# Will this change to a Trainium2 kernel pass its check?

The kernel runs 3 model parts in a row (ditl, mixerb, mamba370) on the 8 cores of one Trainium2 chip. It is written with Tile and Bass and kept as a source tree under src/, which a build step joins into one file. The check builds it, runs it in the instruction-level simulator with the race detector on, and compares the outputs with a reference. The source before the change passes.

## The change

~~~diff
--- a/src/common/mlp.py
+++ b/src/common/mlp.py
@@ -37,7 +37,7 @@
             src = out[:, 0 : len(tiles) * N].rearrange("p (f r t) -> p f r t", f=len(tiles), r=8)
             part, first = parts[tiles[0] // 4], tiles[0] % 4
             dst = part[:, :, first : first + len(tiles), :].rearrange("p r f t -> p f r t")
-            lane = (dve, act)[i % 2]
+            lane = (dve, act)[bank % 2]
             lane.after(ready)
             m_copy = lane.up(nc.vector.tensor_copy(dst, src) if lane is dve else nc.scalar.copy(dst, src))
             sec.free(m_copy, part)
--- a/src/ditl/ffn.py
+++ b/src/ditl/ffn.py
@@ -13,7 +13,7 @@
         _up(prog, sec, half)
 def down(prog, half, step):
     with prog.section(f"ffn_down_{half}{step}") as sec:
-        _down(prog, sec, half, None, DOWN[2 * step : 2 * step + 2])
+        _down(prog, sec, half, None, DOWN[step : step + 1])
 def _up(prog, sec, half):
     sb, h2, hid, root = prog.sb, prog.sb("h2_all_" + half), prog.sb("hid_" + half), prog.sb("root_all_" + half)
     idle.table(prog, "gelu")
--- a/src/ditl/loads.py
+++ b/src/ditl/loads.py
@@ -22,7 +22,7 @@
     parts = [(mod[:, i : i + 1024], w[:, 2048 + i : 3072 + i]) for i in range(0, 4096, 1024)]
     down = ins["ditl_w_down"]
     mats = [matrix(sb(n), ins["ditl_" + n][:, :], run=1024) for n in ("w_o", "w_up")]
-    return [(mod, parts)] + mats + [matrix(sb("w_dn_0"), down[0:256, :])], [matrix(sb("w_dn_1"), down[256:512, :], run=1024)]
+    return [(mod, parts)] + mats + [matrix(sb(f"w_dn_{i}"), down[256 * i : 256 * i + 256, :]) for i in range(2)]
 def sliced(prog):
     sb, ins, pid = prog.sb, prog.ins, prog.rank["pool"]
     own = [(sb("xo")[32 * i : 32 * i + 32, :], ins["ditl_x"][bass.ds(pid * 32 + 256 * i, 32), :]) for i in range(2)]
--- a/src/mamba370/config.py
+++ b/src/mamba370/config.py
@@ -11,6 +11,6 @@
 DT_BIAS, A_LOG, SKIP = 0, 4, 8
 ENTER_BANK, DT_BANK, TALL, RUN = 0, 2, 16, 32
 U_BANKS, GATE_BANK, DECAY_BANKS, CONV_BANKS = (3, 4, 3, 4), 7, (5, 6), (0, 1)
-LINK_BANK, TURN_BANK, MIX_BANKS = 6, 4, (7, 2)
-OUT, SS_BANK, SUM_BANKS = ((0, (0, 1)), (1, (2, 3)), (5, (4, 5)), (3, (6, 7))), 4, (2, 3)
+LINK_BANK, TURN_BANK, MIX_BANKS = 3, 4, (7, 2)
+OUT, SS_BANK, SUM_BANKS = ((0, (0, 1)), (1, (2, 3)), (6, (4, 5)), (5, (6, 7))), 4, (2, 3)
 
--- a/src/mamba370/plan.py
+++ b/src/mamba370/plan.py
@@ -11,8 +11,8 @@
             decay.mask(prog, h)
         idle.keep_warm(prog, sec, GATE_BANK, 5)
         proj.dt(prog, sec)
+        proj.gate(prog, 0)
         m_tall = norm.tall(prog, sec)
-        proj.gate(prog, 0)
         gates = proj.gate(prog, 1)
         softplus = decay.exponent(prog, sec, m_tall)
         m_dt, m_a = decay.dt(prog, softplus)
--- a/src/mixerb/fold.py
+++ b/src/mixerb/fold.py
@@ -13,7 +13,7 @@
                 inst = nc.tensor.matmul(shift[:, m : m + 1], w[:, ft, m * 128 : (m + 1) * 128], bias16[:, ft : ft + 1], start=ft == 0, stop=ft == FT - 1)
         dve.after(pe.up(inst))
         if block == 0:
-            idle.keep_warm(prog, sec, WARM_BANK, 3)
+            idle.keep_warm(prog, sec, WARM_BANK, 5)
         for ft in range(FT):
             gain = col[:, G_C[block] + ft : G_C[block] + ft + 1]
             m = dve.up(nc.vector.tensor_scalar(w[:, ft, :], w[:, ft, :], gain, None, ALU.mult))
--- a/src/schedule.py
+++ b/src/schedule.py
@@ -36,14 +36,16 @@
         fold.scale(prog, 0)
         fold.add_up(prog, 0)
         mixer.mix(prog, 0, sb("y0_all_b"))
+        ffn.down(prog, "a", 0)
         mixer_sums.begin(prog, 0, sb("y0_b")[:, 0:6, :])
+        gains.spread(prog, 1)
+        ffn.down(prog, "a", 1)
         mamba_setup.diagonals(prog)
-        gains.spread(prog, 1)
-        ffn.down(prog, "a", 0)
         mixer.add(prog, 0, "x2", sb("x2_own"))
         load_last(prog)
         fold.scale(prog, 1)
-        ffn.down(prog, "a", 1)
+        for step in (2, 3):
+            ffn.down(prog, "a", step)
         fold.add_up(prog, 1)
         exchange.let_pass("x2_all")
         exchange.scatter_parts("part_a")
@@ -64,7 +66,7 @@
         exchange.settle("sp", ["w_in", "w_om", "cd1", "cu1", "td1", "vec_b"])
         mamba.finish(prog)
 def load_ditl(prog):
-    prog.stream.run("loads_ditl", ditl_loads.rest(prog)[0], after=prog.sb("mod_all_a"))
+    prog.stream.run("loads_ditl", ditl_loads.rest(prog), after=prog.sb("mod_all_a"))
 def load_own(prog):
     vec = prog.sb("vec_b")
     prog.read_rank("pool")
@@ -73,7 +75,7 @@
 def load_down(prog):
     vec = prog.sb("vec_b")
     vectors = vector_rows(vec, mixerb_loads.vectors(prog.ins)) + mamba_loads.vectors(prog, vec)
-    loads = ditl_loads.rest(prog)[1] + [(vec, vectors)] + mixerb_loads.rows(prog) + mixerb_loads.block(prog, 0, run=1024)[0:3]
+    loads = [(vec, vectors)] + mixerb_loads.rows(prog) + mixerb_loads.block(prog, 0, run=1024)[0:3]
     prog.stream.run("loads_down", loads, after=prog.sb("h2_all_b"))
 def load_later(prog):
     loads = mixerb_loads.block(prog, 0)[3:] + mamba_loads.heads(prog) + mixerb_loads.block(prog, 1)[0:3]
~~~

## Review

The diff moves calls in src/mamba370/plan.py (proj.gate before norm.tall) and changes LINK_BANK and OUT in src/mamba370/config.py. This look opens plan.py whole: in what order do the users of the banks run, and where do LINK_BANK and OUT come in?

~~~text
$ cat -n src/mamba370/plan.py | sed -n '1,70p'
1	from src.common import idle
2	from src.mamba370 import conv, decay, mixing, norm, out, proj
3	from src.mamba370.config import DECAY_BANKS, GATE_BANK, GET, HEADS, PUT, VAL
4	def share_stats(prog):
5	    norm.stats(prog)
6	    prog.exchange.gather("rms", prog.sb("rms_mine"))
7	def run(prog):
8	    sb, act, dve = prog.sb, prog.act, prog.dve
9	    with prog.section("mamba") as sec:
10	        for h in (0, 1):
11	            decay.mask(prog, h)
12	        idle.keep_warm(prog, sec, GATE_BANK, 5)
13	        proj.dt(prog, sec)
14	        m_tall = norm.tall(prog, sec)
15	        proj.gate(prog, 0)
16	        gates = proj.gate(prog, 1)
17	        softplus = decay.exponent(prog, sec, m_tall)
18	        m_dt, m_a = decay.dt(prog, softplus)
19	        u = {GET: proj.u_tile(prog, GET)}
20	        m_neg = decay.runs(prog, sec, m_a)
21	        spread = [decay.spread(prog, sec, h) for h in (0, 1)]
22	        fades = [decay.fade(prog, 0, spread[0], m_neg), decay.fade(prog, 1, spread[1])]
23	        gu = proj.scale_gates(prog, gates)
24	        ub = {GET: proj.scale_u(prog, GET, u[GET])}
25	        u[PUT] = proj.u_tile(prog, PUT)
26	        ub[PUT] = proj.scale_u(prog, PUT, u[PUT])
27	        for h, tile in ((2, GET), (3, PUT)):
28	            decay.mask(prog, h, fades[h - 2])
29	            fades.append(decay.fade(prog, h, decay.spread(prog, sec, h)))
30	            both = conv.convolve(prog, tile, ub[tile])
31	        idle.table(prog, "silu")
32	        get_put = conv.silu(prog, GET, both)
33	        for tile in (VAL, VAL + 1):
34	            u[tile] = proj.u_tile(prog, tile, ub[tile - 2])
35	            ub[tile] = proj.scale_u(prog, tile, u[tile])
36	        linked = mixing.link(prog, get_put, fades[3])
37	        for tile in (VAL, VAL + 1):
38	            both = conv.convolve(prog, tile, ub[tile])
39	        m_sg = conv.silu_gates(prog, gu)
40	        values = conv.silu(prog, VAL, both)
41	        turned = mixing.turn_values(prog, values)
42	        mixing.skips(prog, gu, m_neg)
43	        idle.keep_warm(prog, sec, DECAY_BANKS[0], 2)
44	        lf = [mixing.weights(prog, h, linked, fades[h]) for h in range(HEADS)]
45	        m_vdt = mixing.values(prog, turned, m_dt)
46	        mixed = [mixing.heads(prog, i, lf[2 * i + 1], m_vdt) for i in range(2)]
47	        gated, squares = zip(*(mixing.gate(prog, i, mixed[i], m_sg) for i in range(2)))
48	        idle.keep_warm(prog, sec, DECAY_BANKS[0], 1)
49	        out.parts(prog, sec, gated, squares)
50	        idle.table(prog, "exp")
51	        work = [sb(n) for n in ("ub", "gu", "uc", "sg", "dt_pre", "dt_low", "dt", "a", "rate", "neg_run",
52	                                "fade", "lf", "vdt", "m2", "sqm", "diag", "ident", "rms_all")]
53	        for lane in prog.lanes:
54	            sec.hold(lane, *work)
55	        for lane in (act, dve):
56	            sec.hold(lane, *prog.banks.pairs)
57	    prog.exchange.scatter_parts("partu")
58	def finish(prog):
59	    out.finish(prog)
60	    for half in ("_0", "_1"):
61	        prog.exchange.gather("y2" + half, prog.sb("y2_row" + half))
62	    out.store(prog)
~~~

plan.py showed link at line 36 before the VAL convolve at lines 37-38, and out.parts at line 49; it named neither LINK_BANK nor OUT. This grep over src/mamba370, for LINK_BANK, OUT and other bank constants, asks where they are used.

~~~text
$ grep -rnE 'LINK_BANK|TURN_BANK|MIX_BANKS|\bOUT\b|SS_BANK|SUM_BANKS|U_BANKS|GATE_BANK|DECAY_BANKS|CONV_BANKS|ENTER_BANK|DT_BANK' src/mamba370
src/mamba370/mixing.py:3:from src.mamba370.config import GET, HEADS, LINK_BANK, MIX_BANKS, PUT, T, TURN_BANK, VAL
src/mamba370/mixing.py:7:    uc, out = sb("uc"), prog.banks.f32(LINK_BANK)
src/mamba370/mixing.py:13:    uc, bank = sb("uc"), prog.banks.b16(TURN_BANK)
src/mamba370/mixing.py:23:        src = prog.banks.b16(TURN_BANK)[:, j * 256 : (j + 1) * 256].rearrange("p (h e) -> p h e", h=HEADS)
src/mamba370/mixing.py:30:    return dve.up(nc.vector.tensor_tensor(sb("lf")[:, head, :], sb("fade")[:, head, :], prog.banks.f32(LINK_BANK)[:, 0:384], ALU.mult))
src/mamba370/mixing.py:35:        nc.tensor.matmul(prog.banks.f32(MIX_BANKS[i])[:, 0:T], sb("diag")[:, 16 + i, :], sb("uc")[:, VAL + i, :], start=True, stop=True)
src/mamba370/mixing.py:38:    out, vdt, lf = prog.banks.f32(MIX_BANKS[i]), sb("vdt"), sb("lf")
src/mamba370/mixing.py:49:    m = dve.up(nc.vector.tensor_tensor(m2[:, i, :], prog.banks.f32(MIX_BANKS[i])[:, 0:T], sb("sg")[:, i, :], ALU.mult))
src/mamba370/proj.py:3:from src.mamba370.config import DT_BANK, GATE_BANK, HEADS, KT, T, U_BANKS, W_DT, W_GATE, W_U
src/mamba370/proj.py:8:    y, w, out = sb("y1_all"), sb("w_in"), prog.banks.f32(DT_BANK)
src/mamba370/proj.py:22:    return channels(prog, prog.banks.f32(U_BANKS[tile])[:, 0:T], W_U[tile])
src/mamba370/proj.py:24:    return channels(prog, prog.banks.f32(GATE_BANK)[:, i * T : (i + 1) * T], W_GATE + 128 * i)
src/mamba370/proj.py:28:    return dve.up(nc.vector.tensor_tensor(sb("ub")[:, tile, 3 : 3 + T], prog.banks.f32(U_BANKS[tile])[:, 0:T], root(prog), ALU.mult))
src/mamba370/proj.py:32:    src = prog.banks.f32(GATE_BANK)[:, 0 : 2 * T].rearrange("p (i t) -> p i t", i=2)
src/mamba370/norm.py:3:from src.mamba370.config import A_LOG, DT_BANK, ENTER_BANK, EPS, HEADS, SOURCE, TALL
src/mamba370/norm.py:9:        deviation(prog, sec, sb("rms_mine"), SOURCE, EPS, ENTER_BANK, m)
src/mamba370/norm.py:16:    out = prog.banks.f32(DT_BANK)
src/mamba370/config.py:12:ENTER_BANK, DT_BANK, TALL, RUN = 0, 2, 16, 32
src/mamba370/config.py:13:U_BANKS, GATE_BANK, DECAY_BANKS, CONV_BANKS = (3, 4, 3, 4), 7, (5, 6), (0, 1)
src/mamba370/config.py:14:LINK_BANK, TURN_BANK, MIX_BANKS = 6, 4, (7, 2)
src/mamba370/config.py:15:OUT, SS_BANK, SUM_BANKS = ((0, (0, 1)), (1, (2, 3)), (5, (4, 5)), (3, (6, 7))), 4, (2, 3)
src/mamba370/decay.py:2:from src.mamba370.config import DECAY_BANKS, DT_BANK, DT_BIAS, HEADS, RUN, TALL
src/mamba370/decay.py:6:    pre, low, src, heads = sb("dt_pre"), sb("dt_low"), prog.banks.f32(DT_BANK), sb("heads")
src/mamba370/decay.py:26:    out = prog.banks.f32(DT_BANK)[:, RUN : RUN + 2 * HEADS]
src/mamba370/decay.py:35:    out = prog.banks.f32(DECAY_BANKS[head % 2]).rearrange("p (b c) -> p b c", b=2)[:, :, 0:128]
src/mamba370/decay.py:39:    a, step, out = sb("a"), sb("steps"), prog.banks.f32(DECAY_BANKS[head % 2])
src/mamba370/decay.py:49:    src, out, neg = prog.banks.f32(DECAY_BANKS[head % 2]), sb("fade"), sb("neg_run")
src/mamba370/plan.py:3:from src.mamba370.config import DECAY_BANKS, GATE_BANK, GET, HEADS, PUT, VAL
src/mamba370/plan.py:12:        idle.keep_warm(prog, sec, GATE_BANK, 5)
src/mamba370/plan.py:43:        idle.keep_warm(prog, sec, DECAY_BANKS[0], 2)
src/mamba370/plan.py:48:        idle.keep_warm(prog, sec, DECAY_BANKS[0], 1)
src/mamba370/conv.py:2:from src.mamba370.config import CONV_BANKS, T
src/mamba370/conv.py:6:    out = prog.banks.f32(CONV_BANKS[tile // 2])[:, tile % 2 * T : (tile % 2 + 1) * T]
src/mamba370/conv.py:15:    return act.up(nc.scalar.activation(dst, prog.banks.f32(CONV_BANKS[first // 2]), ACTF.Silu))
src/mamba370/out.py:6:from src.mamba370.config import EPS, FT, OUT, OWN, SS_BANK, SUM_BANKS, T
src/mamba370/out.py:12:    both, ss = prog.both("partu"), prog.banks.f32(SS_BANK)[:, 0:T]
src/mamba370/out.py:19:    down_parts(prog, sec, rows_of(sb("w_om")), sb("m2"), both, gated, OUT, midway=sum_squares)
src/mamba370/out.py:25:    banks = [prog.banks.f32(b) for b in SUM_BANKS]
src/mamba370/out.py:39:        sec.hold(dve, y1, rst, tmp, prog.banks.pair(SUM_BANKS[0] // 2), prog.banks.pair(ROW_BANKS[1] // 2))
src/mamba370/out.py:40:        sec.hold(prog.act, sb("eps"), rst, prog.banks.pair(SUM_BANKS[0] // 2), prog.banks.pair(ROW_BANKS[0] // 2))
~~~

The grep gave every use of the constants in src/mamba370. Hazard one: LINK_BANK 3 now equals U_BANKS[0] and U_BANKS[2], read at proj.py:28. Hazard two: OUT now uses banks 6 and 5, and keep_warm at plan.py:43 and 48 uses bank 5. What does link wait on in mixing.py, and on which engine do the readers of its bank run?

~~~text
$ cat -n src/mamba370/mixing.py | sed -n '1,60p'
1	from concourse import mybir
2	from src.common.elementwise import along
3	from src.mamba370.config import GET, HEADS, LINK_BANK, MIX_BANKS, PUT, T, TURN_BANK, VAL
4	ALU, ACTF = mybir.AluOpType, mybir.ActivationFunctionType
5	def link(prog, *ready):
6	    nc, sb, pe = prog.nc, prog.sb, prog.pe
7	    uc, out = sb("uc"), prog.banks.f32(LINK_BANK)
8	    pe.after(*ready)
9	    nc.tensor.matmul(out[:, 0:T], uc[:, PUT, 0:128], uc[:, GET, :], start=True, stop=True)
10	    return pe.up(nc.tensor.matmul(out[:, T : T + 128], uc[:, PUT, 128:256], uc[:, GET, 128:256], start=True, stop=True))
11	def turn_values(prog, *ready):
12	    nc, sb, pe = prog.nc, prog.sb, prog.pe
13	    uc, bank = sb("uc"), prog.banks.b16(TURN_BANK)
14	    pe.after(*ready)
15	    for j in range(2):
16	        for i in range(2):
17	            inst = nc.tensor.transpose(bank[:, j * 256 + i * 128 : j * 256 + (i + 1) * 128], uc[:, VAL + i, j * 128 : (j + 1) * 128], sb("ident")[:])
18	    return pe.up(inst)
19	def values(prog, *ready):
20	    nc, sb, dve = prog.nc, prog.sb, prog.dve
21	    dve.after(*ready)
22	    for j in range(2):
23	        src = prog.banks.b16(TURN_BANK)[:, j * 256 : (j + 1) * 256].rearrange("p (h e) -> p h e", h=HEADS)
24	        dst = sb("vdt")[:, j, :].rearrange("p (h e) -> p h e", h=HEADS)
25	        m = dve.up(nc.vector.tensor_tensor(dst, src, along(sb("dt")[:, j, :], 64), ALU.mult))
26	    return m
27	def weights(prog, head, *ready):
28	    nc, sb, dve = prog.nc, prog.sb, prog.dve
29	    dve.after(*ready)
30	    return dve.up(nc.vector.tensor_tensor(sb("lf")[:, head, :], sb("fade")[:, head, :], prog.banks.f32(LINK_BANK)[:, 0:384], ALU.mult))
31	def skips(prog, *free):
32	    nc, sb = prog.nc, prog.sb
33	    prog.pe.after(*free)
34	    for i in range(2):
35	        nc.tensor.matmul(prog.banks.f32(MIX_BANKS[i])[:, 0:T], sb("diag")[:, 16 + i, :], sb("uc")[:, VAL + i, :], start=True, stop=True)
36	def heads(prog, i, *ready):
37	    nc, sb, pe = prog.nc, prog.sb, prog.pe
38	    out, vdt, lf = prog.banks.f32(MIX_BANKS[i]), sb("vdt"), sb("lf")
39	    pe.after(*ready)
40	    for h in (2 * i, 2 * i + 1):
41	        rows = slice(64 * (h % 2), 64 * (h % 2) + 64)
42	        nc.tensor.matmul(out[rows, 0:T], vdt[:, 0, h * 64 : (h + 1) * 64], lf[:, h, 0:T], start=False, stop=False, skip_group_check=True)
43	        inst = nc.tensor.matmul(out[rows, 128:T], vdt[:, 1, h * 64 : (h + 1) * 64], lf[:, h, T:384], start=False, stop=True, skip_group_check=True)
44	    return pe.up(inst)
45	def gate(prog, i, *ready):
46	    nc, sb, act, dve = prog.nc, prog.sb, prog.act, prog.dve
47	    m2 = sb("m2")
48	    dve.after(*ready)
49	    m = dve.up(nc.vector.tensor_tensor(m2[:, i, :], prog.banks.f32(MIX_BANKS[i])[:, 0:T], sb("sg")[:, i, :], ALU.mult))
50	    act.after(m)
51	    return m, act.up(nc.scalar.activation(sb("sqm")[:, i, :], m2[:, i, :], ACTF.Square))
~~~

The same two bank hazards from the grep stand, and a third joins them: plan.py lines 14-15 swap norm.tall and proj.gate. What do u_tile, scale_u and gate in proj.py wait on, and does any wait for the GATE_BANK or U_BANKS overwrites ride on norm.tall?

~~~text
$ cat -n src/mamba370/proj.py | sed -n '1,45p'
1	from concourse import mybir
2	from src.common.elementwise import across
3	from src.mamba370.config import DT_BANK, GATE_BANK, HEADS, KT, T, U_BANKS, W_DT, W_GATE, W_U
4	from src.mamba370.norm import root
5	ALU = mybir.AluOpType
6	def dt(prog, sec):
7	    nc, sb, pe = prog.nc, prog.sb, prog.pe
8	    y, w, out = sb("y1_all"), sb("w_in"), prog.banks.f32(DT_BANK)
9	    for j in range(2):
10	        for q in range(4):
11	            for ft in range(KT):
12	                nc.tensor.matmul(out[32 * q : 32 * q + 32, j * HEADS : (j + 1) * HEADS], y[:, 4 * j + q, ft, :], w[:, ft, W_DT : W_DT + HEADS],
13	                                 start=ft == 0, stop=ft == KT - 1)
14	    sec.hold(pe, y, w)
15	def channels(prog, out, first):
16	    nc, pe, y, w = prog.nc, prog.pe, prog.sb("y1_all"), prog.sb("w_in")
17	    for ft in range(KT):
18	        inst = nc.tensor.matmul(out, w[:, ft, first : first + 128], y[:, :, ft, :], start=ft == 0, stop=ft == KT - 1)
19	    return pe.up(inst)
20	def u_tile(prog, tile, *free):
21	    prog.pe.after(*free)
22	    return channels(prog, prog.banks.f32(U_BANKS[tile])[:, 0:T], W_U[tile])
23	def gate(prog, i):
24	    return channels(prog, prog.banks.f32(GATE_BANK)[:, i * T : (i + 1) * T], W_GATE + 128 * i)
25	def scale_u(prog, tile, ready):
26	    nc, sb, dve = prog.nc, prog.sb, prog.dve
27	    dve.after(ready)
28	    return dve.up(nc.vector.tensor_tensor(sb("ub")[:, tile, 3 : 3 + T], prog.banks.f32(U_BANKS[tile])[:, 0:T], root(prog), ALU.mult))
29	def scale_gates(prog, ready):
30	    nc, sb, dve = prog.nc, prog.sb, prog.dve
31	    dve.after(ready)
32	    src = prog.banks.f32(GATE_BANK)[:, 0 : 2 * T].rearrange("p (i t) -> p i t", i=2)
33	    return dve.up(nc.vector.tensor_tensor(sb("gu")[:], src, across(root(prog), 2), ALU.mult))
~~~

link (mixing.py:5-10) waits only on its arguments, get_put and fades[3] by plan.py:36; proj.py:28 reads the U bank on the vector engine, and gate holds no wait on norm.tall. Do the conv.py lines behind both and get_put wait for scale_u of VAL, before link writes bank 3?

~~~text
$ cat -n src/mamba370/conv.py | sed -n '1,30p'
1	from concourse import mybir
2	from src.mamba370.config import CONV_BANKS, T
3	ACTF = mybir.ActivationFunctionType
4	def convolve(prog, tile, ready):
5	    nc, sb, pe = prog.nc, prog.sb, prog.pe
6	    out = prog.banks.f32(CONV_BANKS[tile // 2])[:, tile % 2 * T : (tile % 2 + 1) * T]
7	    pe.after(ready)
8	    for tap in range(4):
9	        inst = nc.tensor.matmul(out, sb("diag")[:, 4 * tile + tap, :], sb("ub")[:, tile, tap : tap + T], start=tap == 0, stop=tap == 3)
10	    return pe.up(inst)
11	def silu(prog, first, ready):
12	    nc, act = prog.nc, prog.act
13	    act.after(ready)
14	    dst = prog.sb("uc")[:, first : first + 2, :].rearrange("p i t -> p (i t)")
15	    return act.up(nc.scalar.activation(dst, prog.banks.f32(CONV_BANKS[first // 2]), ACTF.Silu))
16	def silu_gates(prog, ready):
17	    nc, sb, act = prog.nc, prog.sb, prog.act
18	    act.after(ready)
19	    return act.up(nc.scalar.activation(sb("sg")[:].rearrange("p i t -> p (i t)"), sb("gu")[:].rearrange("p i t -> p (i t)"), ACTF.Silu))
~~~

From plan.py:22-36, fades[3] is the other wait that link gets, and the decay bank 6 was the old LINK_BANK. On which engine does decay.fade end, and is its last mark placed before the scale_u of VAL at plan.py:35?

~~~text
$ cat -n src/mamba370/decay.py | sed -n '1,62p'
1	from concourse import mybir
2	from src.mamba370.config import DECAY_BANKS, DT_BANK, DT_BIAS, HEADS, RUN, TALL
3	ALU, ACTF = mybir.AluOpType, mybir.ActivationFunctionType
4	def exponent(prog, sec, ready):
5	    nc, sb, act, dve = prog.nc, prog.sb, prog.act, prog.dve
6	    pre, low, src, heads = sb("dt_pre"), sb("dt_low"), prog.banks.f32(DT_BANK), sb("heads")
7	    dve.after(ready)
8	    for j in range(2):
9	        m = dve.up(nc.vector.scalar_tensor_tensor(pre[:, j, :], src[:, j * HEADS : (j + 1) * HEADS], src[:, TALL + j : TALL + j + 1],
10	                                                  heads[:, DT_BIAS : DT_BIAS + HEADS], ALU.mult, ALU.add))
11	    dve.after(m)
12	    dve.after(dve.up(nc.vector.tensor_scalar(low[:], pre[:], -1.0, None, ALU.mult)))
13	    act.after(dve.up(nc.vector.tensor_tensor(low[:], low[:], pre[:], ALU.min)))
14	    act.after(act.up(nc.scalar.activation(low[:], low[:], ACTF.Exp)))
15	    sec.hold(dve, heads)
16	    return act.up(nc.scalar.activation(low[:], low[:], ACTF.Ln, bias=1.0))
17	def dt(prog, softplus):
18	    nc, sb, dve = prog.nc, prog.sb, prog.dve
19	    dts = sb("dt")
20	    dve.after(softplus)
21	    m_dt = dve.up(nc.vector.scalar_tensor_tensor(dts[:], sb("dt_pre")[:], 0.0, sb("dt_low")[:], ALU.max, ALU.add))
22	    dve.after(m_dt)
23	    return m_dt, dve.up(nc.vector.scalar_tensor_tensor(sb("a")[:], dts[:], -1.0, sb("rate")[:].unsqueeze(1).to_broadcast([128, 2, HEADS]), ALU.mult, ALU.mult))
24	def runs(prog, sec, ready):
25	    nc, sb, pe, dve = prog.nc, prog.sb, prog.pe, prog.dve
26	    out = prog.banks.f32(DT_BANK)[:, RUN : RUN + 2 * HEADS]
27	    pe.after(ready)
28	    m = pe.up(nc.tensor.matmul(out, sb("steps")[:, 0:128], sb("a")[:].rearrange("p j h -> p (j h)"), start=True, stop=True))
29	    sec.hold(pe, sb("a"), sb("steps"))
30	    dve.after(m)
31	    return dve.up(nc.vector.tensor_scalar(sb("neg_run")[:].rearrange("p j h -> p (j h)"), out, -1.0, None, ALU.mult))
32	def mask(prog, head, *bank_free):
33	    nc, sb = prog.nc, prog.sb
34	    prog.pe.after(*bank_free)
35	    out = prog.banks.f32(DECAY_BANKS[head % 2]).rearrange("p (b c) -> p b c", b=2)[:, :, 0:128]
36	    nc.tensor.matmul(out, sb("ident")[:], sb("mask")[:].unsqueeze(1).to_broadcast([128, 2, 128]), start=True, stop=False, skip_group_check=True)
37	def spread(prog, sec, head, *ready):
38	    nc, sb, pe = prog.nc, prog.sb, prog.pe
39	    a, step, out = sb("a"), sb("steps"), prog.banks.f32(DECAY_BANKS[head % 2])
40	    summand = lambda j: a[:, j, head : head + 1].to_broadcast([128, 128])
41	    pe.after(*ready)
42	    nc.tensor.matmul(out[:, 0:256], summand(0), step[:, 0:256], start=False, stop=False, skip_group_check=True)
43	    inst = nc.tensor.matmul(out[:, 128:384].rearrange("p (b t) -> p b t", b=2), summand(1), step[:, 0:128].unsqueeze(1).to_broadcast([128, 2, 128]),
44	                            start=False, stop=True, skip_group_check=True)
45	    sec.hold(pe, sb("mask"), sb("ident"))
46	    return pe.up(inst)
47	def fade(prog, head, *ready):
48	    nc, sb, act = prog.nc, prog.sb, prog.act
49	    src, out, neg = prog.banks.f32(DECAY_BANKS[head % 2]), sb("fade"), sb("neg_run")
50	    act.after(*ready)
51	    for j, cols in enumerate((slice(0, 256), slice(256, 384))):
52	        m = act.up(nc.scalar.activation(out[:, head, cols], src[:, cols], ACTF.Exp, bias=neg[:, j, head : head + 1]))
53	    return m
~~~

The grep showed U_BANKS as (3, 4, 3, 4) but printed no index for VAL. Which index has VAL in config.py, and so does U_BANKS[VAL] name bank 3, the new LINK_BANK of the diff?

~~~text
$ cat -n src/mamba370/config.py | sed -n '1,16p'
1	EPS = 1e-5
2	FT = 8
3	SOURCE = (0, 1, 2, 3, 4, 5, 0, 1)
4	KT = 6
5	T = 256
6	HEADS = 4
7	OWN = 32
8	GET, PUT, VAL = 0, 1, 2
9	W_U, W_GATE, W_DT = (128, 0, 256, 384), 512, 768
10	G_A, TAP_PG, TAP_VAL, G_O = 48, 56, 64, 72
11	DT_BIAS, A_LOG, SKIP = 0, 4, 8
12	ENTER_BANK, DT_BANK, TALL, RUN = 0, 2, 16, 32
13	U_BANKS, GATE_BANK, DECAY_BANKS, CONV_BANKS = (3, 4, 3, 4), 7, (5, 6), (0, 1)
14	LINK_BANK, TURN_BANK, MIX_BANKS = 6, 4, (7, 2)
15	OUT, SS_BANK, SUM_BANKS = ((0, (0, 1)), (1, (2, 3)), (5, (4, 5)), (3, (6, 7))), 4, (2, 3)
~~~

The lines read so far use prog.banks.f32 and the lanes' after and up as the ordering. Where in src are these defined, so that it can be settled whether a bank access itself adds any wait between pe and dve?

~~~text
$ grep -rnE 'def (after|up|f32|b16|pair|pairs|hold|free|section|keep_warm|down_parts|table)\b|class ' src
src/ditl/attention.py:47:class Attention:
src/ditl/ffn.py:11:def up(prog, half):
src/mixerb/channel_mix.py:11:    def up(m):
src/common/idle.py:2:def table(prog, name):
src/common/idle.py:4:def keep_warm(prog, sec, bank, n):
src/common/arena.py:16:class Arena:
src/common/banks.py:4:class Banks:
src/common/banks.py:7:    def pair(self, i):
src/common/banks.py:9:    def f32(self, bank):
src/common/banks.py:11:    def b16(self, bank):
src/common/stream.py:2:class Queue:
src/common/stream.py:8:class Stream:
src/common/lanes.py:2:class Lane:
src/common/lanes.py:6:    def up(self, inst):
src/common/lanes.py:10:    def after(self, *marks):
src/common/lanes.py:14:class Section:
src/common/lanes.py:23:    def free(self, mark, *tensors):
src/common/lanes.py:25:    def hold(self, lane, *tensors):
src/common/mlp.py:22:def down_parts(prog, sec, w, hid, parts, made, groups, free=(), midway=None):
src/common/exchange.py:12:class Exchange:
src/common/program.py:9:class Program:
src/common/program.py:20:    def section(self, name):
src/build.py:43:class Module:
src/build.py:112:            self.edit(n.lineno, line.index(n.name.encode(), line.index(b"class " if isinstance(n, ast.ClassDef) else b"def ", n.col_offset) + 4), n.name, self.prefix + n.name)
~~~

config.py puts VAL at 2, so U_BANKS[VAL] is bank 3; decay.fade and conv.silu end on act, and convolve waits for its argument. The grep gave src/common/lanes.py. Does Lane.up or Lane.after add a pe wait on dve beyond the marks passed, for link at plan.py:36?

~~~text
$ cat -n src/common/lanes.py | sed -n '1,50p'
1	ENGINES = ("pe", "act", "dve", "pool")
2	class Lane:
3	    def __init__(self, tc, name, engine):
4	        self.name, self.eng, self.n = name, engine, 0
5	        self.sem = tc.alloc_semaphore("lane_" + name)
6	    def up(self, inst):
7	        inst.then_inc(self.sem, 1)
8	        self.n += 1
9	        return (self, self.n)
10	    def after(self, *marks):
11	        for m in marks:
12	            if m is not None:
13	                self.eng.wait_ge(m[0].sem, m[1])
14	class Section:
15	    def __init__(self, prog, name):
16	        self.prog, self.name, self.done, self.held = prog, name, {}, []
17	    def __enter__(self):
18	        for lane in self.prog.lanes:
19	            lane.n = 0
20	        self.guard = self.prog.tc.tile_critical(name=self.name, done=self.done)
21	        self.guard.__enter__()
22	        return self
23	    def free(self, mark, *tensors):
24	        self.done.setdefault((mark[0].sem, mark[1]), []).extend(t[:] for t in tensors)
25	    def hold(self, lane, *tensors):
26	        self.held.append((lane, tensors))
27	    def loaded(self, sem, count, *tensors):
28	        self.done.setdefault((sem, count), []).extend(t[:] for t in tensors)
29	    def __exit__(self, kind, value, trace):
30	        if kind is None:
31	            for lane, tensors in [h for h in self.held if h[0].n]:
32	                self.free((lane, lane.n), *tensors)
33	            for lane in self.prog.lanes:
34	                if lane.n:
35	                    self.done.setdefault((lane.sem, lane.n), [])
36	        return self.guard.__exit__(kind, value, trace)
37	def make_lanes(tc):
38	    nc = tc.nc
39	    return [Lane(tc, n, e) for n, e in zip(ENGINES, (nc.tensor, nc.scalar, nc.vector, nc.gpsimd))]
~~~

Open from the diff is the mlp.py hunk, where the copy lane now follows bank parity rather than i; the OUT change makes the third pair 6 and the fourth 5. Which marks does down_parts pass before it writes banks 6 and 5, and what does sec.free see?

~~~text
$ cat -n src/common/mlp.py | sed -n '1,60p'
1	from concourse import mybir
2	ALU, ACTF = mybir.AluOpType, mybir.ActivationFunctionType
3	N = 256
4	def up_gelu(prog, sec, w, tiles, hid, bias, banks, scale):
5	    nc, pe, dve = prog.nc, prog.pe, prog.dve
6	    outs, done = [prog.banks.f32(banks[m])[:, 0:N] for m in range(hid.shape[1])], []
7	    for m, out in enumerate(outs):
8	        for k, tile in enumerate(tiles):
9	            inst = nc.tensor.matmul(out, w[:, k, m * 128 : (m + 1) * 128], tile, start=k == 0, stop=k == len(tiles) - 1)
10	        done.append(pe.up(inst))
11	    sec.hold(pe, w)
12	    sec.hold(dve, *(prog.banks.pair(pair) for pair in sorted({b // 2 for b in banks})))
13	    return gelu_scaled(prog, outs, done, scale[0], scale[1], hid, bias)
14	def gelu_scaled(prog, outs, done, factor, pre, hid, bias, first=0):
15	    nc, act, dve = prog.nc, prog.act, prog.dve
16	    made = []
17	    for m, out in enumerate(outs, first):
18	        dve.after(done[m - first])
19	        act.after(dve.up(nc.vector.tensor_tensor(pre[:, m, :], out, factor, ALU.mult)))
20	        made.append(act.up(nc.scalar.activation(hid[:, m, :], pre[:, m, :], ACTF.Gelu_apprx_tanh, bias=bias[:, m : m + 1])))
21	    return made
22	def down_parts(prog, sec, w, hid, parts, made, groups, free=(), midway=None):
23	    nc, pe, act, dve = prog.nc, prog.pe, prog.act, prog.dve
24	    last = hid.shape[1] - 1
25	    for m in range(last + 1):
26	        pe.after(made[m] if made else None)
27	        for i, (bank, tiles) in enumerate(groups):
28	            if m == 0 and i < len(free):
29	                pe.after(free[i])
30	            out = prog.banks.f32(bank)
31	            for k, ft in enumerate(tiles):
32	                inst = nc.tensor.matmul(out[:, k * N : (k + 1) * N], w[m][:, ft * 128 : (ft + 1) * 128], hid[:, m, :],
33	                                        start=m == 0 and k == 0, stop=m == last, skip_group_check=True)
34	            if m < last:
35	                continue
36	            ready = pe.up(inst)
37	            src = out[:, 0 : len(tiles) * N].rearrange("p (f r t) -> p f r t", f=len(tiles), r=8)
38	            part, first = parts[tiles[0] // 4], tiles[0] % 4
39	            dst = part[:, :, first : first + len(tiles), :].rearrange("p r f t -> p f r t")
40	            lane = (dve, act)[i % 2]
41	            lane.after(ready)
42	            m_copy = lane.up(nc.vector.tensor_copy(dst, src) if lane is dve else nc.scalar.copy(dst, src))
43	            sec.free(m_copy, part)
44	            sec.hold(lane, prog.banks.pair(bank // 2))
45	            if midway and i == len(groups) // 2 - 1:
46	                midway()
47	    sec.hold(pe, hid)
48	def rows_of(w):
49	    return [w[:, m, :] for m in range(w.shape[1])]
50	def add_up(prog, sec, out, parts, begun=False):
51	    nc, pe, at = prog.nc, prog.pe, 0
52	    for part in parts:
53	        view = part[:].rearrange("p s f t -> p s (f t)")
54	        n = view.shape[2]
55	        for s in range(8):
56	            inst = nc.tensor.matmul(out[:, at : at + n], prog.sb("ident")[:], view[:, s], start=s == 0 and not begun, stop=s == 7, skip_group_check=begun)
57	        at += n
58	        m = pe.up(inst)
59	        sec.free(m, part)
60	    sec.free(m, prog.sb("ident"))
~~~

Open from the diff is the ffn.py hunk: down takes one DOWN entry per step and schedule.py calls four steps. How many entries has DOWN in ffn.py, and what do _down and its waits need from each step?

~~~text
$ cat -n src/ditl/ffn.py | sed -n '1,65p'
1	from concourse import mybir
2	from src.common import idle
3	from src.common.mlp import down_parts, rows_of, up_gelu
4	from src.common.elementwise import along
5	from src.ditl.config import FT, OWN
6	ALU = mybir.AluOpType
7	UP_BANKS, DOWN = (0, 1, 2, 3), ((4, (0, 1)), (5, (2, 3)), (6, (4, 5)), (7, (6, 7)))
8	def both(prog, half):
9	    with prog.section("ffn_" + half) as sec:
10	        _down(prog, sec, half, _up(prog, sec, half))
11	def up(prog, half):
12	    with prog.section("ffn_up_" + half) as sec:
13	        _up(prog, sec, half)
14	def down(prog, half, step):
15	    with prog.section(f"ffn_down_{half}{step}") as sec:
16	        _down(prog, sec, half, None, DOWN[2 * step : 2 * step + 2])
17	def _up(prog, sec, half):
18	    sb, h2, hid, root = prog.sb, prog.sb("h2_all_" + half), prog.sb("hid_" + half), prog.sb("root_all_" + half)
19	    idle.table(prog, "gelu")
20	    made = up_gelu(prog, sec, sb("w_up2"), [h2[:, :, ft, :] for ft in range(FT)], hid, sb("b_up")[:], UP_BANKS,
21	                   scale=(root[:].rearrange("p r t -> p (r t)"), sb("pre")))
22	    sec.hold(prog.act, hid, sb("b_up"), sb("pre"))
23	    sec.hold(prog.dve, root, sb("pre"))
24	    sec.hold(prog.pe, h2)
25	    return made
26	def _down(prog, sec, half, made, groups=DOWN):
27	    nc, sb, pool = prog.nc, prog.sb, prog.pool
28	    hid, x1 = sb("hid_" + half), sb("x1_" + half)
29	    w = prog.both("w_dn")
30	    down_parts(prog, sec, rows_of(w[0]) + rows_of(w[1]), hid, prog.both("part_" + half), made, groups)
31	    sec.hold(prog.pe, *w)
32	    if groups[-1] == DOWN[-1]:
33	        m = pool.up(nc.gpsimd.tensor_tensor(x1[:], x1[:], along(sb("gated")[:], OWN), ALU.add))
34	        sec.free(m, x1, sb("gated"))
~~~

Open from the diff are the schedule.py hunks, which move ffn.down and gains.spread and load w_dn_0 and w_dn_1 in one stream. In what order do the calls and loads around the hunks stand, and which other callers of ffn.down must match its new step size?

~~~text
$ cat -n src/schedule.py | sed -n '14,84p'
14	def run(tc, ins, outs):
15	    prog = Program(tc, ins, outs)
16	    with tc.manual_schedule(), prog.exchange.open() as handle:
17	        prog.exchange.attach(handle)
18	        sb, exchange = prog.sb, prog.exchange
19	        prog.stream.run("loads_vectors", ditl_loads.vectors(prog), "act")
20	        prog.stream.run("loads_first", ditl_loads.first(prog))
21	        consts.first(prog)
22	        qkv.frame(prog)
23	        ditl.modulate(prog)
24	        load_own(prog)
25	        load_ditl(prog)
26	        ditl.begin(prog)
27	        ditl.attend(prog)
28	        ditl.project(prog)
29	        consts.later(prog)
30	        load_down(prog)
31	        ditl.feed_forward(prog)
32	        exchange.let_pass("y0_all_b")
33	        exchange.gather("y0_rest", sb("y0_b")[:, 6:8, :])
34	        load_later(prog)
35	        gains.spread(prog, 0)
36	        fold.scale(prog, 0)
37	        fold.add_up(prog, 0)
38	        mixer.mix(prog, 0, sb("y0_all_b"))
39	        mixer_sums.begin(prog, 0, sb("y0_b")[:, 0:6, :])
40	        mamba_setup.diagonals(prog)
41	        gains.spread(prog, 1)
42	        ffn.down(prog, "a", 0)
43	        mixer.add(prog, 0, "x2", sb("x2_own"))
44	        load_last(prog)
45	        fold.scale(prog, 1)
46	        ffn.down(prog, "a", 1)
47	        fold.add_up(prog, 1)
48	        exchange.let_pass("x2_all")
49	        exchange.scatter_parts("part_a")
50	        mixer.mix(prog, 1, sb("x2_all"))
51	        idle.table(prog, "exp")
52	        mamba_setup.fold_gain(prog)
53	        mixer_sums.begin(prog, 1, sb("x2_own")[:])
54	        finish.finish(prog, "a")
55	        mixer.add(prog, 1, "y1", sb("y1"))
56	        mamba.share_stats(prog)
57	        exchange.let_pass("y1_all")
58	        exchange.gather("y0_a", sb("y0_a"))
59	        mamba_setup.join(prog)
60	        finish.store(prog, "b")
61	        mamba.run(prog)
62	        mixer_sums.store(prog)
63	        finish.store(prog, "a")
64	        exchange.settle("sp", ["w_in", "w_om", "cd1", "cu1", "td1", "vec_b"])
65	        mamba.finish(prog)
66	def load_ditl(prog):
67	    prog.stream.run("loads_ditl", ditl_loads.rest(prog)[0], after=prog.sb("mod_all_a"))
68	def load_own(prog):
69	    vec = prog.sb("vec_b")
70	    prog.read_rank("pool")
71	    loads = ditl_loads.sliced(prog) + [(vec, mamba_loads.own_taps(prog, vec))] + mixerb_loads.own(prog)
72	    prog.stream.run("loads_own", loads, "pool")
73	def load_down(prog):
74	    vec = prog.sb("vec_b")
75	    vectors = vector_rows(vec, mixerb_loads.vectors(prog.ins)) + mamba_loads.vectors(prog, vec)
76	    loads = ditl_loads.rest(prog)[1] + [(vec, vectors)] + mixerb_loads.rows(prog) + mixerb_loads.block(prog, 0, run=1024)[0:3]
77	    prog.stream.run("loads_down", loads, after=prog.sb("h2_all_b"))
78	def load_later(prog):
79	    loads = mixerb_loads.block(prog, 0)[3:] + mamba_loads.heads(prog) + mixerb_loads.block(prog, 1)[0:3]
80	    prog.stream.run("loads_later", loads, after=prog.sb("y0_all_b"))
81	def load_last(prog):
82	    prog.read_rank("sp")
83	    loads = mixerb_loads.block(prog, 1)[3:] + mamba_loads.all_of(prog) + mamba_loads.own_values(prog)
84	    prog.stream.run("loads_last", loads, after=prog.sb("x2_all"))
~~~

lanes.py:6-13 showed that up and after add only the marks passed; down_parts chooses the copy lane after its matmuls; DOWN has four entries, matching four steps in schedule.py. Left open: SBUF room for w_dn_1, PSUM pairs of mixer_sums, the keep_warm count of 5. Does the unguarded overwrite of bank 3 decide the run?

## Verdict

1. LINK_BANK goes from 6 to 3. config.py:8 and 13 put VAL at 2 and U_BANKS[2] at bank 3, so link shares a bank with the u tile of VAL.
2. plan.py:34-35: pe writes u[VAL] to bank 3 and dve reads it in scale_u (proj.py:28), mark ub[VAL].
3. link (plan.py:36, mixing.py:5-10) writes bank 3 on pe after get_put and fades[3] only. Both are act marks (conv.py:15, decay.py:52); they follow pe work issued before u[VAL]. u_tile for tile 3 waits on ub[1]. The first pe wait on ub[VAL] is convolve at plan.py:38, after link. lanes.py:6-13 adds nothing. The write and dve's read are unordered; with bank 6, act's fade read was covered by fades[3].
4. OUT banks 6 and 5: fade reads precede link through fades[3], and pe runs in order. This is closed on those lines.
5. proj.gate before norm.tall: gate writes bank 7, tall bank 2; scale_gates waits on gates (proj.py:31). norm.py was not read beyond the grep, so this is likely harmless.
6. mlp.py: the lane waits on ready and frees with its own mark. DOWN has four entries for four steps, and the last still adds x1 (ffn.py:32).
7. Open: room and queue order for w_dn_1, PSUM pairs around mixer_sums.begin, and keep_warm 5. Step 3 weighs most.

Forecast: data race.

## The check

~~~text
tile_stack_ditl_mixerb_mamba370.py: 49 modules, 1925 lines
E   concourse.bass_interp.WorkerRaceCondition: Worker process crashed during simulation: 1 (exit code 1), 2 (exit code 1), 3 (exit code 1), 4 (exit code 1), 5 (exit code 1), 6 (exit code 1), 7 (exit code 1), 8 (exit code 1)
E   Worker 1 raised bass_rust.PsumBankConflict: PSUM bank conflict (core 0): PE WRITE(pair1) and the earlier DVE READ(pair1) both use PSUM bank 3, partitions 0-31, and nothing orders them: the earlier instruction is DVE instruction #192 and engine PE is only synchronized with DVE instructions through #191. Two engines may not access one 2048-byte PSUM bank within the same 32-partition quadrant at the same time, reads included and whether or not their bytes overlap (here partitions 0-127 on DVE and 0-127 on PE): the bank is one single-ported RAM per partition and the hardware does not arbitrate. On trn2 the NEFF runs to completion and NRT reports TRAINIUM_NC_ERROR_TYPE_PSUM_COLLISION (NRT_EXEC_COMPLETED_WITH_ERR, code 1004), a colliding read can return corrupted data and a colliding Activation or DVE write is mostly dropped; measured for every pairing of a PE write, an Activation read or write and a DVE read or write in one block, clean across quadrants and across banks. Order the two with a semaphore wait, or put them on different banks. (neuron-cc's scheduler fences such pairs, in a
E   Prior Instruction I-2599 : DVE TensorTensor wait:S[lane_pe]>=145 out=[dt.bfloat16@timed_kernel/ub_183_set+523:[[1040, 128], [1, 256]]] in=[dt.float32@pair1_set+512:[[1024, 128], [1, 256]], dt.float32@timed_kernel/rms_all_250_set:[[256, 128], [1, 256]]] op=AluOpType.mult  update:S[lane_dve]++1 layer=timed_kernel
E   Current Instruction I-2611 :  PE Matmult wait:S[lane_act]>=108 out=[dt.float32@pair1_set+512:[[1024, 128], [1, 256]]] in=[dt.bfloat16@timed_kernel/uc_216_set:[[1024, 128], [1, 256]], dt.bfloat16@timed_kernel/uc_216_set+256:[[1024, 128], [1, 128]]] start_tensor_calc=True stop_tensor_calc=True tile_size=(128, 128) tile_position=(0, 0)  layer=timed_kernel
E   Prior READ AP: PhysicalAccessPattern(ap=[[1024, 128], [1, 256]], offset=512, dtype=dt.float32, dynamic_ap_info=None, memref='pair1', memsetref='pair1_set', shape_register=None, bass_ap=None)
E   Current WRITE AP: PhysicalAccessPattern(ap=[[1024, 128], [1, 256]], offset=512, dtype=dt.float32, dynamic_ap_info=None, memref='pair1', memsetref='pair1_set', shape_register=None, bass_ap=None)
E   Prior Instruction Traceback:
E     File "test_sim_stack_ditl_mixerb_mamba370.py", line 1161, in test_tile_stack_ditl_mixerb_mamba370
E       _rtest()
E     File "test_sim_stack_ditl_mixerb_mamba370.py", line 867, in test_tile_stack_ditl_mixerb_mamba370
E       _ret = tile_stack_ditl_mixerb_mamba370_kernel(tc, ins, outs)
E     File "src/main.py:8, in tile_stack_ditl_mixerb_mamba370_kernel
E       schedule__run(tc, ins, outs)
E     File "src/schedule.py:63, in schedule__run
E       mamba370_plan__run(prog)
E     File "src/mamba370/plan.py:35, in mamba370_plan__run
E       ub[tile] = mamba370_proj__scale_u(prog, tile, u[tile])
E     File "src/mamba370/proj.py:28, in mamba370_proj__scale_u
E       return dve.up(nc.vector.tensor_tensor(sb("ub")[:, tile, 3 : 3 + mamba370_config__T], prog.banks.f32(mamba370_config__U_BANKS[tile])[:, 0:mamba370_config__T], mamba370_norm__root(prog), mamba370_proj__ALU.mult))
E   Current Instruction Traceback:
E     File "test_sim_stack_ditl_mixerb_mamba370.py", line 1161, in test_tile_stack_ditl_mixerb_mamba370
E       _rtest()
E     File "test_sim_stack_ditl_mixerb_mamba370.py", line 867, in test_tile_stack_ditl_mixerb_mamba370
E       _ret = tile_stack_ditl_mixerb_mamba370_kernel(tc, ins, outs)
E     File "src/main.py:8, in tile_stack_ditl_mixerb_mamba370_kernel
E       schedule__run(tc, ins, outs)
E     File "src/schedule.py:63, in schedule__run
E       mamba370_plan__run(prog)
E     File "src/mamba370/plan.py:36, in mamba370_plan__run
E       linked = mamba370_mixing__link(prog, get_put, fades[3])
E     File "src/mamba370/mixing.py:9, in mamba370_mixing__link
E       nc.tensor.matmul(out[:, 0:mamba370_config__T], uc[:, mamba370_config__PUT, 0:128], uc[:, mamba370_config__GET, :], start=True, stop=True)
E   (The other workers' errors are in this exception's `raised`, and on stderr.)
1 failed
~~~

## Finding the cause

The run answered that the overwrite of bank 3 decides it: PE at mixing.py:9 against the DVE read at proj.py:28. The output named none of the hazards left open in the review. Does a wait of link on the scale of VAL cure the conflict, and does the rest of the change then pass?

The message names a PsumBankConflict on bank 3: the PE matmul of link (mixing.py:9) writes it, the DVE scale_u of the first VAL tile (proj.py:28, called at plan.py:35) reads it, and PE is synchronized with DVE only through #191, while the read is #192. LINK_BANK = 3 in config.py:14 set it off, since U_BANKS[2] is also 3. link waits for get_put and fades[3], both marks of act, and the wait on ub[VAL] comes only with the convolve at plan.py:38, after link. Passing ub[VAL] to link adds that wait. It closes no cycle: scale_u waits for u[VAL], whose matmuls stand ahead of link on PE. The new LINK_BANK stays.

~~~diff
--- a/src/mamba370/plan.py
+++ b/src/mamba370/plan.py
@@ -33,7 +33,7 @@
         for tile in (VAL, VAL + 1):
             u[tile] = proj.u_tile(prog, tile, ub[tile - 2])
             ub[tile] = proj.scale_u(prog, tile, u[tile])
-        linked = mixing.link(prog, get_put, fades[3])
+        linked = mixing.link(prog, get_put, fades[3], ub[VAL])
         for tile in (VAL, VAL + 1):
             both = conv.convolve(prog, tile, ub[tile])
         m_sg = conv.silu_gates(prog, gu)
~~~

The conflict on bank 3 between mixing.py:9 and proj.py:28 disappears, because PE then waits for the DVE mark of ub[VAL]. The kernel likely passes; the load order and the PSUM pairs around mixer_sums.begin remain unread, so a second fault there is possible but less likely.

~~~text
tile_stack_ditl_mixerb_mamba370.py: 49 modules, 1925 lines
Relative error of output 0 in the simulator: 2.399e-03
Relative error of output 1 in the simulator: 4.899e-03
Relative error of output 2 in the simulator: 6.423e-03
1 passed
~~~

## Why

With LINK_BANK = 3 in src/mamba370/config.py, link (mixing.py:9) writes on PE the PSUM bank that the DVE scale_u of the first VAL tile (proj.py:28, called at plan.py:35) reads, since U_BANKS[2] is 3 too. link waited for get_put and fades[3], both marks of act; the wait on ub[VAL] came with the convolve at plan.py:38, after link. The check stopped with a PsumBankConflict on bank 3: DVE instruction #192 read it, while PE was synchronized with DVE through #191. Passing ub[VAL] to link, with the rest of the change kept, gave a run that passed. In these runs, link on bank 3 without a wait for that DVE read failed, while link on bank 3 with the ub[VAL] mark held.

Read before the verdict: src/mamba370/plan.py:1-70, src/mamba370/mixing.py:1-60, src/mamba370/proj.py:1-45, src/mamba370/conv.py:1-30, src/mamba370/decay.py:1-62, src/mamba370/config.py:1-16, src/common/lanes.py:1-50, src/common/mlp.py:1-60, src/ditl/ffn.py:1-65, src/schedule.py:14-84.
